# Will this change to a Trainium2 kernel pass its check?

The kernel runs 3 model parts in a row (pythia1b, helium, granmoe) on the 8 cores of one Trainium2 chip. It is written with Tile and Bass and kept as a source tree under src/, which a build step joins into one file. The check builds it, runs it in the instruction-level simulator with the race detector on, and compares the outputs with a reference. The source before the change passes.

## The change

~~~diff
--- a/src/common/fold.py
+++ b/src/common/fold.py
@@ -10,23 +10,26 @@
     pairs = recv.rearrange("p (q r) t -> p q r t", r=2)
     k.hold(k.dve, k.now("dve"))
     k.settle("dve", k.dve.tensor_tensor(tmp, pairs[:, 0], pairs[:, 1], ALU.add))
-    yield
     for q in range(2, CORES // 2):
         k.settle("dve", k.dve.tensor_tensor(tmp, tmp, pairs[:, q], ALU.add))
-        yield
     k.settle("dve", k.dve.tensor_tensor(tmp[:, 0, :], tmp[:, 0, :], tmp[:, 1, :], ALU.add))
-    yield
-def to_rows(k, own, pieces, bank, engine, *ready):
-    n = pieces[0][0].stop - pieces[0][0].start
-    k.bank(bank)
+def to_rows(k, own, pieces, bank, engines, *ready):
+    n, one = pieces[0][0].stop - pieces[0][0].start, len(set(engines)) == 1
+    banks = [bank if one else bank + m for m in range(len(pieces))]
+    for b in set(banks):
+        k.bank(b)
     k.hold(k.pe, *ready)
-    out = k.a.bf16(bank, n, len(pieces), 2, P)
-    for m, (tokens, _) in enumerate(pieces):
+    outs = [k.a.bf16(bank, n, len(pieces), 2, P)[:, m] if one else k.a.bf16(banks[m], n, 2, P) for m in range(len(pieces))]
+    turned, marks = [], []
+    for (tokens, _), out in zip(pieces, outs):
         for j in range(2):
-            last = k.pe.transpose(out[:, m, j, :], own[:, j, tokens], k.a["ident"])
-    on, copy = (k.dve, k.dve.tensor_copy) if engine == "dve" else (k.act, k.act.copy)
-    k.hold(on, k.done("pe", last))
-    marks = [k.done(engine, copy(piece.rearrange("p (q j) -> p j q", j=2), out[:, m])) for m, (_, piece) in enumerate(pieces)]
-    k.release(bank, marks[-1])
+            last = k.pe.transpose(out[:, j, :], own[:, j, tokens], k.a["ident"])
+        turned.append(k.done("pe", last))
+    for m, (_, piece) in enumerate(pieces):
+        on, copy = (k.dve, k.dve.tensor_copy) if engines[m] == "dve" else (k.act, k.act.copy)
+        k.hold(on, turned[-1 if one else m])
+        marks.append(k.done(engines[m], copy(piece.rearrange("p (q j) -> p j q", j=2), outs[m])))
+    for b in set(banks):
+        k.release(b, marks[-1] if one else marks[banks.index(b)])
     return marks
 
--- a/src/granmoe/body.py
+++ b/src/granmoe/body.py
@@ -1,4 +1,4 @@
-from itertools import chain, islice
+from itertools import islice
 from src.common.fold import to_rows
 from src.common.shapes import LATE
 from src.granmoe import attend, finish, project
@@ -6,13 +6,13 @@
 from src.helium import finish as h_finish
 from src.pythia1b import finish as p_finish
 from src.pythia1b import second
-FILL = (1, 5)
+FILL = (2, 4)
 def take(steps, n=99):
     for _ in islice(steps, n):
         pass
 def decode(k, lane_1):
     k.act.preload_act_table_set("natural_log_exp_and_others")
-    late, sums = second.down_late(k, (0, 1, 2, 3)), chain(h_finish.fold(k, 0), h_finish.fold(k, 1))
+    late = second.down_late(k, (0, 1, 2, 3))
     squared = project.inputs(k, 6)
     take(lane_1)
     h_body.send_lane(k, 1)
@@ -21,22 +21,19 @@
     take(late, FILL[0])
     project.keep(k, 5, projected)
     scored = attend.scores(k, 4)
-    take(sums, 2)
-    top = attend.top(k, 4, scored)
-    take(sums, 1)
-    powers = attend.powers(k, 4, top)
-    take(sums, 1)
+    powers = attend.powers(k, 4, attend.top(k, 4, scored))
     take(late, FILL[1])
     attend.sums(k, (6, 7), powers)
-    mixed = attend.mix(k, 5)
     take(late)
     k.late_parts = k.now("act")
+    mixed = attend.mix(k, 5)
+    folded = [h_finish.fold(k, 0, 0)]
     k.part_z = attend.output(k, 4, mixed)
-    take(sums)
+    folded.append(h_finish.fold(k, 1, 1))
+    halves = [(slice(96 * n, 96 * n + 96), k.a["piece_h"][:, n, :]) for n in range(2)]
+    k.pieces_h = to_rows(k, k.a["own_h"], halves, 2, ("act", "dve"), *folded)
     finish.residual(k, 6)
-def rows(k):
-    halves = [(slice(96 * n, 96 * n + 96), k.a["piece_h"][:, n, :]) for n in range(2)]
-    k.pieces_h = to_rows(k, k.a["own_h"], halves, 2, "dve", k.folded_h)
+def late_rows(k):
     folded = p_finish.fold_late(k, 5)
-    (k.piece_late,) = to_rows(k, k.a["own_late"], [(slice(0, LATE), k.a["piece_late"])], 3, "act", folded)
+    (k.piece_late,) = to_rows(k, k.a["own_late"], [(slice(0, LATE), k.a["piece_late"])], 7, ("act",), folded)
 
--- a/src/helium/body.py
+++ b/src/helium/body.py
@@ -24,7 +24,7 @@
         gate_up.join(k, f)
         if f == 0:
             halves = [(slice(96 * n, 96 * n + 96), k.a["piece_b"][:, n, :]) for n in range(2)]
-            k.pieces_b = to_rows(k, k.a["own_b"], halves, 1, "dve", k.folded_b)
+            k.pieces_b = to_rows(k, k.a["own_b"], halves, 1, ("dve", "dve"), k.folded_b)
         gate_up.scale(k, f + 2, filled if f == 0 else gate_up.single(k, f + 2))
     gate_up.join(k, 4)
     gate_up.join(k, 5)
@@ -47,5 +47,5 @@
     send = exchange.lane_of(k.a["send_h"], lane)
     exchange.scatter(k, f"part_h{lane}", send, k.a[f"recv_h{lane}"], k.now("act"), k.now("dve"), arrival(k, "gated"))
 def early_rows(k):
-    (k.piece_early,) = to_rows(k, k.a["own_early"], [(slice(0, EARLY), k.a["piece_early"])], 5, "act", k.folded_early)
+    (k.piece_early,) = to_rows(k, k.a["own_early"], [(slice(0, EARLY), k.a["piece_early"])], 5, ("act",), k.folded_early)
 
--- a/src/helium/finish.py
+++ b/src/helium/finish.py
@@ -1,10 +1,13 @@
 from src.common.exchange import arrival
-from src.common.fold import sum_parts
-from src.common.kit import ALU
-from src.common.shapes import HALF
-def fold(k, j):
-    k.hold(k.dve, arrival(k, f"part_h{j}"))
-    yield from sum_parts(k, k.a[f"recv_h{j}"])
-    parts = k.a["fold_tmp"][:, 0, :HALF]
-    k.folded_h = k.done("dve", k.dve.tensor_tensor(k.a["own_h"][:, j, :], parts, k.a["own_b"][:, j, :], ALU.add))
+from src.common.fold import add_parts
+from src.common.shapes import HALF, P
+def fold(k, j, bank):
+    k.bank(bank)
+    k.hold(k.pe, arrival(k, f"part_h{j}"))
+    out = k.a.f32(bank, P, HALF)
+    k.pe.matmul(out, k.a["ident"], k.a["own_b"][:, j, :], start=True, stop=False, skip_group_check=True)
+    k.hold(k.dve, add_parts(k, out, k.a[f"recv_h{j}"]))
+    mark = k.done("dve", k.dve.tensor_copy(k.a["own_h"][:, j, :], out))
+    k.release(bank, mark)
+    return mark
 
--- a/src/helium/gate_up.py
+++ b/src/helium/gate_up.py
@@ -1,5 +1,5 @@
 from src.common.kit import ACT, ALU
-from src.common.shapes import CORES, HALF
+from src.common.shapes import HALF
 from src.helium.config import tile_rows
 BANKS = (0, 2, 3, 4, 5, 6, 7)
 def _weights(k, name, i, lane, f):
@@ -10,26 +10,25 @@
     else:
         block, load = k.a["h_up_hi"][:, i - 6, :], k.loaded["h_up_hi0"]
     return block.rearrange("p (j c) -> p j c", j=2)[:, lane, 128 * f : 128 * f + tile_rows(f)], load
+ORDER = [(lane, i) for lane in range(2) for i in range(6)] + [(lane, i) for i in (6, 7) for lane in range(2)]
 def _product(k, f, which, lane, i):
     w, loaded = _weights(k, ("w_gate", "h_up")[which], i, lane, f)
     k.hold(k.pe, k.h_in_ready[lane, i], loaded)
-    out, first, last = k.a.f32(BANKS[f], tile_rows(f), 2, HALF)[:, which, :], (lane, i) == (0, 0), (lane, i) == (1, CORES - 1)
+    out, first, last = k.a.f32(BANKS[f], tile_rows(f), 2, HALF)[:, which, :], (lane, i) == ORDER[0], (lane, i) == ORDER[-1]
     return k.pe.matmul(out, w, k.a[f"h_in{lane}"][:, i, :], start=first and which == 0, stop=last, skip_group_check=True)
 def together(k, tiles):
     for f in tiles:
         k.bank(BANKS[f])
-    for lane in range(2):
-        for i in range(CORES):
-            for f in tiles:
-                for which in range(2):
-                    inst = _product(k, f, which, lane, i)
+    for lane, i in ORDER:
+        for f in tiles:
+            for which in range(2):
+                inst = _product(k, f, which, lane, i)
     return k.done("pe", inst)
 def single(k, f):
     k.bank(BANKS[f])
     for which in range(2):
-        for lane in range(2):
-            for i in range(CORES):
-                inst = _product(k, f, which, lane, i)
+        for lane, i in ORDER:
+            inst = _product(k, f, which, lane, i)
     return k.done("pe", inst)
 def scale(k, f, filled):
     rows = tile_rows(f)
--- a/src/pythia1b/finish.py
+++ b/src/pythia1b/finish.py
@@ -28,13 +28,11 @@
     return mark
 def fold_b(k, lane, bank, opened):
     k.hold(k.dve, arrival(k, f"part_b{lane}"))
-    for _ in sum_parts(k, k.a[f"recv_b{lane}"]):
-        pass
+    sum_parts(k, k.a[f"recv_b{lane}"])
     return _add(k, "b", lane, bank, k.a["fold_tmp"][:, 0, :HALF], opened)
 def fold_early(k, bank, opened):
     k.hold(k.dve, arrival(k, "part_early"))
-    for _ in sum_parts(k, k.a["recv_early"]):
-        pass
+    sum_parts(k, k.a["recv_early"])
     return [_add(k, "early", j, bank, k.a["fold_tmp"][:, 0, j * EARLY : (j + 1) * EARLY], opened) for j in range(2)][-1]
 def fold_late(k, bank):
     residual(k, "late", bank)
--- a/src/pythia1b/prompt.py
+++ b/src/pythia1b/prompt.py
@@ -8,13 +8,14 @@
     warm(k, 58)
     norm.emit(k)
     vectors.transpose_gains(k)
-    warm(k, 4)
-    vectors.transpose_others(k, (4, 5), lambda: warm(k, 4))
+    warm(k, 6)
+    vectors.transpose_others(k, (4, 5), lambda: warm(k, 6))
 def projections(k):
     filled = {}
     for n in spread.ROW_ORDER:
         for pair in range(2):
             filled[pair] = spread.transpose(k, n, pair)
+        warm(k, 9 if n == spread.ROW_ORDER[-1] else 4)
     for pair in range(8):
         spread.evacuate(k, pair, filled[pair])
         for d in (2 * pair, 2 * pair + 1):
--- a/src/schedule.py
+++ b/src/schedule.py
@@ -18,7 +18,7 @@
         layer_three(k)
         section.finish("x w_v w_q w_k h_a h_m", k.up_done)
         section.finish("w_gate h_up_lo h_up_hi", k.gate_up_done)
-        store.rows_landed(k, section, "rows_b", arrival(k, "x"))
+        store.rows_landed(k, section, "rows_b", arrival(k, "part_h1"))
         section.finish("rows_early", k.piece_early)
         section.finish("rows_h0 rows_h1", *k.pieces_h)
     store.prompt_b(k)
@@ -46,12 +46,11 @@
     k.hold(k.pool, k.softmax_done)
     project.clear(k)
     second.up_first_half(k)
-    k.stream.feed(h_load.up_high(k), k.up_done)
     second.down_second_half(k)
     second.turn_keys(k)
     k.folded_b = [second.gather_half_b(k, lane) for lane in range(2)][-1]
     prepare.repeat_keys(k)
-    rest = h_load.down(k) + g_load.past(k, "v_past", "v_stage") + g_load.output(k)
+    rest = h_load.up_high(k) + h_load.down(k) + g_load.past(k, "v_past", "v_stage") + g_load.output(k)
     k.stream.feed(rest, arrival(k, "y1"), sent(k, "y1"), k.keys_read)
     second.down_early(k, range(0, 8, 2))
     h_body.squares(k, 0)
@@ -78,7 +77,7 @@
     g_body.take(lane_1, 2)
     g_body.decode(k, lane_1)
     second.send_late(k, k.late_parts, arrival(k, "gated"))
-    g_body.rows(k)
+    g_body.late_rows(k)
     z = exchange.Job("z", [(lambda rank: k.a["recv_z"][:, rank, :], k.a["g_part"])], (k.part_z,), from_root=False)
     rows = [exchange.Job(f"rows_h{n}", [row_transfer(k.a["piece_h"][:, n, :], k.a[f"rows_h{n}"])], (k.pieces_h[n],)) for n in range(2)]
     late = exchange.Job("rows_late", [row_transfer(k.a["piece_late"], k.a["rows_late"])], (k.piece_late,))
~~~

## Review

The change moves the Helium fold onto PSUM banks 0 and 1, splits row turning over several banks, reorders weight streaming and changes a rows_landed mark. This read asks what the schedule issues, in which order, around those points before the change.

~~~text
$ cat -n src/schedule.py | sed -n '1,80p'
1	from src.common import consts, exchange, store, vectors
2	from src.common.exchange import arrival, row_transfer, sent
3	from src.granmoe import body as g_body
4	from src.granmoe import finish as g_finish
5	from src.granmoe import load as g_load
6	from src.granmoe import prepare
7	from src.granmoe import project
8	from src.helium import body as h_body
9	from src.helium import load as h_load
10	from src.pythia1b import load, prompt, second
11	def run(k):
12	    with k.open("constants", ends=("pool",)):
13	        consts.emit(k)
14	        prepare.constants(k)
15	    with k.open("stack") as section:
16	        layer_one(k)
17	        layer_two(k)
18	        layer_three(k)
19	        section.finish("x w_v w_q w_k h_a h_m", k.up_done)
20	        section.finish("w_gate h_up_lo h_up_hi", k.gate_up_done)
21	        store.rows_landed(k, section, "rows_b", arrival(k, "x"))
22	        section.finish("rows_early", k.piece_early)
23	        section.finish("rows_h0 rows_h1", *k.pieces_h)
24	    store.prompt_b(k)
25	    for rows, out in (("rows_early", store.prompt_early), ("rows_h0", store.helium_0), ("rows_h1", store.helium_1), ("rows_late", store.prompt_late)):
26	        with k.open(rows) as section:
27	            store.rows_landed(k, section, rows)
28	        out(k)
29	    with k.open("final"):
30	        g_finish.fold(k, 1)
31	        exchange.all_sent(k)
32	    store.decoded(k)
33	def layer_one(k):
34	    for sp_half, act_half in zip(load.prompt(k, 0), load.prompt(k, 1)):
35	        k.stream.load(k.sp, *sp_half)
36	        k.stream.load(k.act, *act_half)
37	    vectors.load_gains(k)
38	    vectors.load_small(k)
39	    k.stream.feed(load.projections(k) + load.up(k) + load.out(k))
40	    vectors.load_rest(k)
41	    k.stream.feed(g_load.projections(k) + g_load.past(k, "k_past", "k_past"))
42	    prompt.front(k)
43	    prompt.projections(k)
44	    k.stream.feed(h_load.gate(k) + h_load.up_low(k), k.k_filled)
45	    prompt.attention_and_up(k)
46	    k.hold(k.pool, k.softmax_done)
47	    project.clear(k)
48	    second.up_first_half(k)
49	    k.stream.feed(h_load.up_high(k), k.up_done)
50	    second.down_second_half(k)
51	    second.turn_keys(k)
52	    k.folded_b = [second.gather_half_b(k, lane) for lane in range(2)][-1]
53	    prepare.repeat_keys(k)
54	    rest = h_load.down(k) + g_load.past(k, "v_past", "v_stage") + g_load.output(k)
55	    k.stream.feed(rest, arrival(k, "y1"), sent(k, "y1"), k.keys_read)
56	    second.down_early(k, range(0, 8, 2))
57	    h_body.squares(k, 0)
58	    second.down_early(k, range(8, 16, 2))
59	    second.send_early(k)
60	    h_body.squares(k, 1)
61	def layer_two(k):
62	    h_body.inputs(k)
63	    h_body.gate_and_up(k)
64	    exchange.signal(k, "gated", k.gate_up_done)
65	    prepare.clear_parts(k)
66	    h_body.down_first(k)
67	    gated = arrival(k, "gated")
68	    jobs = [row_transfer(k.a["piece_b"][:, n, :], k.a["rows_b"][:, n]) for n in range(2)]
69	    exchange.to_root(k, [exchange.Job("rows_b", jobs, (*k.pieces_b, gated))])
70	    exchange.gather(k, "x", k.a["send_x"], k.a["recv_x"], k.shared, gated)
71	    h_body.early_rows(k)
72	    g_body.take(h_body.down_lane(k, 0))
73	    h_body.send_lane(k, 0)
74	    exchange.to_root(k, [exchange.Job("rows_early", [row_transfer(k.a["piece_early"], k.a["rows_early"])], (k.piece_early,))])
75	    prepare.sort_values(k)
76	def layer_three(k):
77	    lane_1 = h_body.down_lane(k, 1)
78	    g_body.take(lane_1, 2)
79	    g_body.decode(k, lane_1)
80	    second.send_late(k, k.late_parts, arrival(k, "gated"))
~~~

The result showed up_high fed at line 49 with k.up_done and rows_landed for rows_b at line 21 with arrival of x. This grep asks where the shared helpers for holds, banks, releases, streams, fold functions and row stores are defined over the whole of src/.

~~~text
$ grep -rnE '^ *def (hold|bank|release|done|now|settle|f32|bf16|feed|load|rows_landed|arrival|sum_parts|add_parts|to_rows|finish|open|warm|up_high|row_transfer|sent|scatter|to_root|gather)\b|add_parts|folded_h|h_up_hi|chain\(' src
src/schedule.py:20:        section.finish("w_gate h_up_lo h_up_hi", k.gate_up_done)
src/common/warm.py:2:def warm(k, count, bank=0):
src/common/kit.py:19:    def open(self, name, ends=("pe", "act", "dve")):
src/common/kit.py:21:    def hold(self, engine, *marks):
src/common/kit.py:23:    def done(self, engine, inst):
src/common/kit.py:25:    def settle(self, engine, inst):
src/common/kit.py:29:    def now(self, engine):
src/common/kit.py:31:    def bank(self, number):
src/common/kit.py:34:    def release(self, number, *marks):
src/common/arena.py:42:    def f32(self, bank, parts, *dims):
src/common/arena.py:46:    def bf16(self, bank, parts, *dims):
src/common/stream.py:7:    def load(self, queue, name, out, in_, *after):
src/common/stream.py:16:    def feed(self, loads, *after):
src/common/order.py:14:    def now(self):
src/common/order.py:22:    def finish(self, names, *marks):
src/common/order.py:63:def hold(k, engine, marks):
src/common/fold.py:3:def add_parts(k, out, recv):
src/common/fold.py:7:def sum_parts(k, recv):
src/common/fold.py:19:def to_rows(k, own, pieces, bank, engine, *ready):
src/common/exchange.py:24:def to_root(k, jobs):
src/common/exchange.py:52:def arrival(k, name):
src/common/exchange.py:54:def sent(k, name):
src/common/exchange.py:60:def scatter(k, name, send, recv, *after):
src/common/exchange.py:66:def gather(k, name, mine, every, *after):
src/common/exchange.py:68:def row_transfer(piece, rows):
src/common/store.py:4:def rows_landed(k, section, rows, *more):
src/pythia1b/finish.py:2:from src.common.fold import add_parts, sum_parts
src/pythia1b/finish.py:43:    k.hold(k.dve, add_parts(k, out, k.a["recv_late"]))
src/granmoe/body.py:15:    late, sums = second.down_late(k, (0, 1, 2, 3)), chain(h_finish.fold(k, 0), h_finish.fold(k, 1))
src/granmoe/body.py:39:    k.pieces_h = to_rows(k, k.a["own_h"], halves, 2, "dve", k.folded_h)
src/build.py:158:def load(name):
src/helium/plan.py:7:    ("h_up_hi", "w1", 49280, (P, 2, 2 * HIDDEN), BF16, "down_b", "gate_up"),
src/helium/finish.py:9:    k.folded_h = k.done("dve", k.dve.tensor_tensor(k.a["own_h"][:, j, :], parts, k.a["own_b"][:, j, :], ALU.add))
src/helium/load.py:13:def up_high(k):
src/helium/load.py:14:    return _blocks(k, "w_up", "h_up_hi", 6, 2)
src/helium/gate_up.py:11:        block, load = k.a["h_up_hi"][:, i - 6, :], k.loaded["h_up_hi0"]
~~~

The grep placed hold, done, settle, bank and release in src/common/kit.py, and h_up_hi at offset 49280 in src/helium/plan.py, written "down_b" to "gate_up". This read asks how kit.py guards banks and what hold, now and settle wait for.

~~~text
$ cat -n src/common/kit.py | sed -n '1,60p'
1	from concourse import mybir
2	from src.common.order import ENGINES, Bank, Count, Section, hold
3	from src.common.stream import Stream
4	ALU = mybir.AluOpType
5	ACT = mybir.ActivationFunctionType
6	class Kit:
7	    def __init__(self, tc, arena, ins, outs):
8	        self.tc, self.nc, self.a, self.ins, self.outs = tc, tc.nc, arena, ins, outs
9	        self.pe, self.act, self.dve = tc.nc.tensor, tc.nc.scalar, tc.nc.vector
10	        self.pool, self.sp = tc.nc.gpsimd, tc.nc.sync
11	        self.counts = {name: Count(self, "count_" + name) for name in ENGINES}
12	        self.banks = [Bank(b) for b in range(8)]
13	        self.section, self.seen = None, {}
14	        self.stream = Stream(self)
15	        self.small = {name: Count(self, "small_" + name, step=16) for name in ("gains", "trig", "biases", "rest")}
16	        self.loaded, self.ports, self.squared = {}, {}, ()
17	    def all_counts(self):
18	        return [*self.counts.values(), *self.stream.slots, *self.small.values()]
19	    def open(self, name, ends=("pe", "act", "dve")):
20	        return Section(self, name, ends)
21	    def hold(self, engine, *marks):
22	        hold(self, engine, marks)
23	    def done(self, engine, inst):
24	        return self.counts[engine].mark(inst)
25	    def settle(self, engine, inst):
26	        mark = self.done(engine, inst)
27	        self.hold(getattr(self, engine), mark)
28	        return mark
29	    def now(self, engine):
30	        return self.counts[engine].now()
31	    def bank(self, number):
32	        self.hold(self.pe, *self.banks[number].free)
33	        self.banks[number].free = ()
34	    def release(self, number, *marks):
35	        self.banks[number].free += marks
~~~

kit.py lines 31 to 35 show a bank hold waits only for the marks released since its last taking, and nothing checks a bank taken twice. This read asks whether add_parts issues its matmuls with an accumulation that stops, and what mark it returns to the DVE copy.

~~~text
$ cat -n src/common/fold.py | sed -n '1,35p'
1	from src.common.kit import ALU
2	from src.common.shapes import CORES, P
3	def add_parts(k, out, recv):
4	    for r in range(CORES):
5	        last = k.pe.matmul(out, k.a["ident"], recv[:, r, :], start=False, stop=r == CORES - 1, skip_group_check=True)
6	    return k.done("pe", last)
7	def sum_parts(k, recv):
8	    width = recv.shape[-1]
9	    tmp = k.a["fold_tmp"][:, :, :width]
10	    pairs = recv.rearrange("p (q r) t -> p q r t", r=2)
11	    k.hold(k.dve, k.now("dve"))
12	    k.settle("dve", k.dve.tensor_tensor(tmp, pairs[:, 0], pairs[:, 1], ALU.add))
13	    yield
14	    for q in range(2, CORES // 2):
15	        k.settle("dve", k.dve.tensor_tensor(tmp, tmp, pairs[:, q], ALU.add))
16	        yield
17	    k.settle("dve", k.dve.tensor_tensor(tmp[:, 0, :], tmp[:, 0, :], tmp[:, 1, :], ALU.add))
18	    yield
19	def to_rows(k, own, pieces, bank, engine, *ready):
20	    n = pieces[0][0].stop - pieces[0][0].start
21	    k.bank(bank)
22	    k.hold(k.pe, *ready)
23	    out = k.a.bf16(bank, n, len(pieces), 2, P)
24	    for m, (tokens, _) in enumerate(pieces):
25	        for j in range(2):
26	            last = k.pe.transpose(out[:, m, j, :], own[:, j, tokens], k.a["ident"])
27	    on, copy = (k.dve, k.dve.tensor_copy) if engine == "dve" else (k.act, k.act.copy)
28	    k.hold(on, k.done("pe", last))
29	    marks = [k.done(engine, copy(piece.rearrange("p (q j) -> p j q", j=2), out[:, m])) for m, (_, piece) in enumerate(pieces)]
30	    k.release(bank, marks[-1])
31	    return marks
~~~

The grep showed src/granmoe/body.py chaining the two Helium folds at line 15 and calling to_rows at line 39. This read asks for the order of bank users in decode before the change.

~~~text
$ cat -n src/granmoe/body.py | sed -n '1,45p'
1	from itertools import chain, islice
2	from src.common.fold import to_rows
3	from src.common.shapes import LATE
4	from src.granmoe import attend, finish, project
5	from src.helium import body as h_body
6	from src.helium import finish as h_finish
7	from src.pythia1b import finish as p_finish
8	from src.pythia1b import second
9	FILL = (1, 5)
10	def take(steps, n=99):
11	    for _ in islice(steps, n):
12	        pass
13	def decode(k, lane_1):
14	    k.act.preload_act_table_set("natural_log_exp_and_others")
15	    late, sums = second.down_late(k, (0, 1, 2, 3)), chain(h_finish.fold(k, 0), h_finish.fold(k, 1))
16	    squared = project.inputs(k, 6)
17	    take(lane_1)
18	    h_body.send_lane(k, 1)
19	    project.root(k, 7, squared)
20	    projected = project.products(k, 5)
21	    take(late, FILL[0])
22	    project.keep(k, 5, projected)
23	    scored = attend.scores(k, 4)
24	    take(sums, 2)
25	    top = attend.top(k, 4, scored)
26	    take(sums, 1)
27	    powers = attend.powers(k, 4, top)
28	    take(sums, 1)
29	    take(late, FILL[1])
30	    attend.sums(k, (6, 7), powers)
31	    mixed = attend.mix(k, 5)
32	    take(late)
33	    k.late_parts = k.now("act")
34	    k.part_z = attend.output(k, 4, mixed)
35	    take(sums)
36	    finish.residual(k, 6)
37	def rows(k):
38	    halves = [(slice(96 * n, 96 * n + 96), k.a["piece_h"][:, n, :]) for n in range(2)]
39	    k.pieces_h = to_rows(k, k.a["own_h"], halves, 2, "dve", k.folded_h)
40	    folded = p_finish.fold_late(k, 5)
41	    (k.piece_late,) = to_rows(k, k.a["own_late"], [(slice(0, LATE), k.a["piece_late"])], 3, "act", folded)
~~~

The bank users of late and early down parts lie in src/pythia1b/second.py according to the calls in schedule.py and src/granmoe/body.py. This read asks what y1, up_done and down_late wait for and release.

~~~text
$ cat -n src/pythia1b/second.py | sed -n '1,75p'
1	from src.common import exchange
2	from src.common.exchange import arrival, both_lanes, lane_of
3	from src.common.shapes import EARLY, HALF
4	from src.granmoe import prepare
5	from src.pythia1b import finish, mlp
6	RESIDUAL_BANK = 1
7	KEY_BANKS = (0, 2, 3, 4)
8	EARLY_TOKENS, LATE_TOKENS = slice(0, EARLY), slice(EARLY, HALF)
9	def up_first_half(k):
10	    for f, bank in enumerate((4, 5, 1, 6, 7, 0, 2, 3)):
11	        mlp.gelu(k, f, 0, bank, mlp.up(k, f, 0, bank))
12	    k.up_done = k.now("pe")
13	    for _ in prepare.fold_weights(k):
14	        pass
15	    k.weights_folded = k.now("dve")
16	def down_second_half(k):
17	    for lane in range(2):
18	        for i in range(8):
19	            d = 2 * i + lane
20	            mlp.down_tiles(k, [d], 1, slice(0, HALF), 4 + i % 4, k.a["send_b"][:, d : d + 1, :])
21	        exchange.scatter(k, f"part_b{lane}", lane_of(k.a["send_b"], lane), k.a[f"recv_b{lane}"], k.now("act"))
22	        if lane == 0:
23	            k.opened_b = finish.residual(k, "b", RESIDUAL_BANK)
24	def turn_keys(k):
25	    transposed = [prepare.transpose_keys(k, group, bank) for group, bank in enumerate(KEY_BANKS)]
26	    k.hold(k.dve, k.weights_folded)
27	    k.hold(k.act, k.weights_folded)
28	    for group, bank in enumerate(KEY_BANKS):
29	        prepare.keep_keys(k, group, bank, transposed[group], ("dve", "act")[group % 2])
30	    k.keys_made = (k.now("dve"), k.now("act"))
31	def gather_half_b(k, lane):
32	    folded = finish.fold_b(k, lane, RESIDUAL_BANK, k.opened_b)
33	    exchange.gather(k, f"y{lane}", k.a["own_b"][:, lane, :], k.a[f"recv_y{lane}"], folded, arrival(k, f"part_b{lane}"))
34	    return folded
35	def down_early(k, tiles):
36	    for d in tiles:
37	        mlp.down_tiles(k, [d, d + 1], 0, EARLY_TOKENS, (5, 6, 7, 4)[d // 2 % 4], k.a["send_early"][:, d : d + 2, :])
38	def send_early(k):
39	    exchange.scatter(k, "part_early", both_lanes(k.a["send_early"]), k.a["recv_early"], k.now("act"))
40	def down_late(k, banks):
41	    for n, bank in enumerate(banks):
42	        d = 4 * n
43	        yield from mlp.down_steps(k, range(d, d + 4), 0, LATE_TOKENS, bank, k.a["send_late"][:, d : d + 4, :], step=2)
44	def send_late(k, *after):
45	    exchange.scatter(k, "part_late", both_lanes(k.a["send_late"]), k.a["recv_late"], *after)
46	    k.down_done = k.now("pe")
~~~

The order of Helium's lanes, sends and banks decides what is on PE before the fold. This read asks for the banks of down_lane.

~~~text
$ cat -n src/helium/body.py | sed -n '1,55p'
1	from src.common import exchange
2	from src.common.exchange import arrival, sent
3	from src.common.fold import to_rows
4	from src.common.shapes import EARLY
5	from src.helium import down, gate_up, norm
6	from src.pythia1b import finish
7	DOWN_BANKS = (0, 1, 2, 3)
8	def squares(k, lane):
9	    norm.squares(k, lane, sent(k, "part_b0"), sent(k, "part_b1"))
10	def inputs(k):
11	    k.h_in_ready = {}
12	    for lane in range(2):
13	        norm.scale_input(k, lane)
14	    norm.add_squares(k)
15	def gate_and_up(k):
16	    k.joined, k.gated = [None] * 7, [None] * 7
17	    k.act.preload_act_table_set("natural_log_exp_and_others")
18	    filled = gate_up.together(k, (0, 1, 2))
19	    norm.root(k, 1)
20	    k.act.preload_act_table_set("silu_and_others")
21	    gate_up.scale(k, 0, filled)
22	    gate_up.scale(k, 1, filled)
23	    for f in range(4):
24	        gate_up.join(k, f)
25	        if f == 0:
26	            halves = [(slice(96 * n, 96 * n + 96), k.a["piece_b"][:, n, :]) for n in range(2)]
27	            k.pieces_b = to_rows(k, k.a["own_b"], halves, 1, "dve", k.folded_b)
28	        gate_up.scale(k, f + 2, filled if f == 0 else gate_up.single(k, f + 2))
29	    gate_up.join(k, 4)
30	    gate_up.join(k, 5)
31	    gate_up.scale(k, 6, gate_up.single(k, 6))
32	    gate_up.join(k, 6)
33	    k.gate_up_done = k.now("pe")
34	def down_first(k):
35	    for d in (0, 1):
36	        down.product(k, d, DOWN_BANKS[d], range(6))
37	    for d in range(8):
38	        bank = DOWN_BANKS[d % 4]
39	        down.keep_part(k, d, bank, down.product(k, d, bank, range(6, 7) if d < 2 else range(7)), "act")
40	    k.folded_early = finish.fold_early(k, 4, finish.residual(k, "early", 4))
41	def down_lane(k, lane):
42	    for n, d in enumerate(range(8 + lane, 16, 2)):
43	        bank = DOWN_BANKS[n % 4]
44	        down.keep_part(k, d, bank, down.product(k, d, bank, range(7)), "dve" if n % 2 else "act")
45	        yield
46	def send_lane(k, lane):
47	    send = exchange.lane_of(k.a["send_h"], lane)
48	    exchange.scatter(k, f"part_h{lane}", send, k.a[f"recv_h{lane}"], k.now("act"), k.now("dve"), arrival(k, "gated"))
49	def early_rows(k):
50	    (k.piece_early,) = to_rows(k, k.a["own_early"], [(slice(0, EARLY), k.a["piece_early"])], 5, "act", k.folded_early)
~~~

This read of src/pythia1b/mlp.py asks how down_late releases banks 0 to 3, which the changed fold and to_rows now take.

~~~text
$ cat -n src/pythia1b/mlp.py | sed -n '1,50p'
1	from src.common.kit import ACT
2	from src.common.shapes import HALF, P, TILES, by_tile
3	from src.pythia1b.config import HID_TILES, LANES
4	from src.pythia1b.plan import B_UP
5	HIDDEN_OF = ("hid_a", "hid_b")
6	def tokens_of(half):
7	    return slice(half * HALF, (half + 1) * HALF)
8	def up(k, f, half, bank):
9	    w = by_tile(k.a["w_up"], LANES)
10	    k.bank(bank)
11	    out = k.a.f32(bank, P, HALF)
12	    for d in range(TILES):
13	        k.hold(k.pe, k.loaded[f"w_up{d // 4}"], k.h_m_ready[d])
14	        cols = w[:, d, :].rearrange("p (q g) -> p g q", g=HID_TILES)[:, f, :]
15	        last = k.pe.matmul(out, cols, k.a["h_m"][:, d, tokens_of(half)], start=d == 0, stop=d == TILES - 1)
16	    return k.done("pe", last)
17	def gelu(k, f, half, bank, filled):
18	    k.hold(k.act, filled)
19	    out, bias = k.a.f32(bank, P, HALF), k.a["bias"][:, B_UP + f : B_UP + f + 1]
20	    hid = k.a[HIDDEN_OF[half]][:, f, :]
21	    k.hid_ready[half, f] = k.done("act", k.act.activation(hid, out, ACT.Gelu_apprx_tanh, bias=bias, scale=1.0))
22	    k.release(bank, k.hid_ready[half, f])
23	def down(k, d, half, tokens, out, start=True):
24	    i, j = divmod(d, 2)
25	    there = slice(half * HALF + tokens.start, half * HALF + tokens.stop)
26	    parts = [("w_o", k.mixed, k.a["w_o"][:, e, :], k.a["mix_t"][:, e, there]) for e in range(2)]
27	    for f in range(HID_TILES):
28	        parts.append((f"w_down{f // 2}", k.hid_ready[half, f], k.a["w_down"][:, f, :], k.a[HIDDEN_OF[half]][:, f, tokens]))
29	    for n, (name, ready, w, moving) in enumerate(parts):
30	        k.hold(k.pe, k.loaded[name], ready)
31	        cols = w.rearrange("p (i q j) -> p i j q", i=8, j=2)[:, i, j, :]
32	        last = k.pe.matmul(out, cols, moving, start=start and n == 0, stop=n == len(parts) - 1, skip_group_check=not start)
33	    return last
34	def down_steps(k, tiles, half, tokens, bank, send, step):
35	    k.bank(bank)
36	    out = k.a.f32(bank, P, len(tiles), tokens.stop - tokens.start)
37	    for n, d in enumerate(tiles):
38	        last = down(k, d, half, tokens, out[:, n, :], start=n == 0)
39	        if n == len(tiles) - 1:
40	            k.hold(k.act, k.done("pe", last))
41	            k.release(bank, k.done("act", k.act.copy(send, out)))
42	        if n % step == step - 1:
43	            yield
44	def down_tiles(k, tiles, half, tokens, bank, send):
45	    for _ in down_steps(k, tiles, half, tokens, bank, send, 1):
46	        pass
~~~

The lines show down_late steps of two tiles in banks 0 to 3, each released at mlp.py line 41, so FILL (2, 4) also completes three banks. This read asks whether attend relied on settled sums for its own vector order.

~~~text
$ cat -n src/granmoe/attend.py | sed -n '1,80p'
1	from concourse import bass_isa, mybir
2	from src.common.kit import ACT, ALU
3	from src.common.shapes import P
4	from src.granmoe.config import LANES, NEW, PADDED, PAIRS, ROWS, SCORE_SCALE, SEQS
5	def rows_of(lane):
6	    return ROWS if lane < LANES - 1 else NEW + 1
7	def scores(k, bank):
8	    k.bank(bank)
9	    k.hold(k.pe, k.q_ready)
10	    out = k.a.f32(bank, P, LANES, 48)
11	    for lane in range(LANES):
12	        if lane == LANES - 1:
13	            k.hold(k.pe, k.key_ready)
14	        for pair in range(PAIRS):
15	            q = k.a["g_q"][:, pair, :, :].rearrange("p a g -> p (a g)")
16	            keys = k.a["keys_t"][:, pair, ROWS * lane : ROWS * lane + P]
17	            last = k.pe.matmul(out[:, lane, 4 * pair : 4 * pair + 4], keys, q, start=True, stop=True)
18	    return k.done("pe", last)
19	def top(k, bank, scored):
20	    out, top = k.a.f32(bank, P, LANES, 48), k.a["g_top"]
21	    k.hold(k.dve, scored)
22	    over_lanes = k.dve.tensor_reduce(top[:, 0, :], out.rearrange("p l n -> p n l"), axis=mybir.AxisListType.X, op=ALU.max)
23	    k.hold(k.pool, k.done("dve", over_lanes))
24	    return k.done("pool", k.pool.partition_all_reduce(top[:, 1, :], top[:, 0, :], P, bass_isa.ReduceOp.max))
25	def powers(k, bank, found):
26	    out, diff = k.a.f32(bank, P, LANES, 48), k.a["g_diff"]
27	    k.hold(k.dve, found)
28	    every = k.a["g_top"][:, 1, :].unsqueeze(1).broadcast_to([P, LANES, 48])
29	    subtracted = k.done("dve", k.dve.tensor_tensor(diff, out, every, ALU.subtract))
30	    k.release(bank, subtracted)
31	    k.hold(k.act, subtracted)
32	    return k.done("act", k.act.activation(k.a["g_p"], diff, ACT.Exp, scale=SCORE_SCALE))
33	def sums(k, banks, powers):
34	    for bank in banks:
35	        k.bank(bank)
36	    k.hold(k.pe, powers)
37	    p, total, new = k.a["g_p"], k.a.f32(banks[0], P, 48), k.a.f32(banks[1], P, 48)
38	    for lane in range(LANES):
39	        rows = rows_of(lane)
40	        last = k.pe.matmul(total, k.a["ones"][:rows, :], p[:rows, lane, :], start=lane == 0, stop=lane == LANES - 1)
41	    summed = k.done("pe", last)
42	    weighed = k.done("pe", k.pe.matmul(new, k.a["pick_new"], p[: NEW + 1, LANES - 1, :], start=True, stop=True))
43	    tmp = k.a["g_tmp"]
44	    k.hold(k.dve, summed)
45	    k.settle("dve", k.dve.reciprocal(tmp[:, 0, :], total))
46	    k.dve.tensor_tensor(tmp[:, 0, :], tmp[:, 0, :], k.a["parity"].rearrange("p r a g -> p (r a g)"), ALU.mult)
47	    k.hold(k.dve, weighed)
48	    v = k.a["g_v"].unsqueeze(2).broadcast_to([P, SEQS, 2])
49	    both = k.dve.tensor_tensor(tmp[:, 1, :].rearrange("p (t g) -> p t g", g=2), new.rearrange("p (t g) -> p t g", g=2), v, ALU.mult)
50	    ready = k.done("dve", both)
51	    for bank in banks:
52	        k.release(bank, ready)
53	def mix(k, bank):
54	    k.bank(bank)
55	    k.hold(k.pe, k.values_made)
56	    out, p = k.a.f32(bank, P, 48), k.a["g_p"]
57	    for pair in range(PAIRS):
58	        for lane in range(LANES):
59	            v, weights = k.a["v_past"][:, lane, P * pair : P * (pair + 1)], p[:ROWS, lane, 4 * pair : 4 * pair + 4]
60	            last = k.pe.matmul(out[:, 4 * pair : 4 * pair + 4], v, weights, start=lane == 0, stop=lane == LANES - 1)
61	    tmp = k.a["g_tmp"]
62	    k.hold(k.dve, k.done("pe", last), k.now("dve"))
63	    added = k.settle("dve", k.dve.tensor_tensor(tmp[:, 2, :], tmp[:, 1, :], out, ALU.add))
64	    k.release(bank, added)
65	    mixed = k.a["g_mix"][:, :PAIRS].rearrange("p r a g -> p (r a g)")
66	    return k.done("dve", k.dve.tensor_tensor(mixed, tmp[:, 2, :], tmp[:, 0, :], ALU.mult))
67	def output(k, bank, mixed):
68	    k.bank(bank)
69	    k.hold(k.pe, mixed, *k.stream.marks("g_wo"))
70	    out = k.a.f32(bank, P, 256)
71	    for i in range(4):
72	        for g in range(2):
73	            weights = k.a["g_mix"][:, :, :, g].rearrange("p r a -> p (r a)")
74	            rows, w = out[PADDED * i : PADDED * (i + 1), :], k.a["g_wo"][:, g, 256 * i : 256 * i + 256]
75	            last = k.pe.matmul(rows, weights, w, start=g == 0, stop=g == 1)
76	    k.hold(k.act, k.done("pe", last))
77	    kept = k.done("act", k.act.copy(k.a["g_part"], out))
78	    k.release(bank, kept)
79	    return kept
~~~

attend.py lines 45 and 62 hold DVE's own count. The change puts attend.output between the two folds in decode, and to_rows between the second fold and residual. This read asks which engines and holds project.inputs, root, products and keep use.

~~~text
$ cat -n src/granmoe/project.py | sed -n '1,60p'
1	from src.common.exchange import arrival
2	from src.common.kit import ALU
3	from src.common.norms import inverse_root
4	from src.common.shapes import CORES, P
5	from src.granmoe.config import PAIRS, PAST, SEQS, TILES, WIDTH
6	def by_group(ap):
7	    return ap.rearrange("p g (r a) -> p r a g", a=2)
8	def clear(k):
9	    k.pool.memset(k.a["g_x"], 0.0)
10	    k.cleared = k.settle("pool", k.pool.memset(k.a["g_mix"], 0.0))
11	def inputs(k, bank):
12	    k.bank(bank)
13	    out = k.a.f32(bank, P, TILES * SEQS)
14	    for j in range(2):
15	        lane = out.rearrange("p (i j t) -> p j i t", i=4, j=2)[:, j]
16	        k.pe.matmul(lane, k.a["ident"], k.a[f"recv_y{j}"][:, 0:4, 168:192], start=j == 0, stop=False, skip_group_check=True)
17	    k.hold(k.pe, arrival(k, "x"))
18	    for r in range(CORES):
19	        last = k.pe.matmul(out, k.a["ident"], k.a["recv_x"][:, r, :], start=False, stop=r == CORES - 1, skip_group_check=True)
20	    x = k.a["g_x"][:, :, :SEQS]
21	    k.hold(k.dve, k.done("pe", last), k.cleared)
22	    k.x_ready = k.done("dve", k.dve.tensor_copy(x, out.rearrange("p (d t) -> p d t", t=SEQS)))
23	    k.release(bank, k.x_ready)
24	    k.hold(k.dve, k.x_ready)
25	    return k.done("dve", k.dve.tensor_tensor(k.a["g_sq"], x, x, ALU.mult))
26	def root(k, bank, squared):
27	    k.bank(bank)
28	    k.hold(k.pe, squared)
29	    out = k.a.f32(bank, P, SEQS)
30	    for d in range(TILES):
31	        last = k.pe.matmul(out, k.a["ones"], k.a["g_sq"][:, d, :], start=d == 0, stop=d == TILES - 1)
32	    k.hold(k.act, k.done("pe", last))
33	    rooted = inverse_root(k, k.a["g_root"], out, WIDTH, k.a["eps"])
34	    k.release(bank, rooted)
35	    k.hold(k.dve, rooted)
36	    root = k.a["g_root"].rearrange("p (r a) -> p r a", a=2).unsqueeze(3).broadcast_to([P, PAIRS, 2, 2])
37	    k.settle("dve", k.dve.tensor_tensor(k.a["g_mask"], k.a["parity"], root, ALU.mult))
38	def products(k, bank):
39	    k.bank(bank)
40	    k.hold(k.pe, k.x_ready)
41	    out = k.a.f32(bank, P, 4, SEQS)
42	    for slot, w in enumerate((k.a["f_q"][:, :, 0, :], k.a["f_q"][:, :, 1, :], k.a["f_k"], k.a["f_v"])):
43	        for d in range(TILES):
44	            last = k.pe.matmul(out[:, slot, :], w[:, d, :], k.a["g_x"][:, d, :SEQS], start=d == 0, stop=d == TILES - 1)
45	    return k.done("pe", last)
46	def keep(k, bank, projected):
47	    out, mask = k.a.f32(bank, P, 4, SEQS), k.a["g_mask"]
48	    k.hold(k.dve, projected)
49	    k.q_ready = k.done("dve", k.dve.tensor_tensor(k.a["g_q"], by_group(out[:, 0:2, :]), mask, ALU.mult))
50	    k.hold(k.dve, k.keys_repeated)
51	    key = out[:, 2, :].rearrange("p (r a) -> p r a", a=2)
52	    k.settle("dve", k.dve.tensor_tensor(k.a["g_ktmp"], key, mask[:, :, :, 0], ALU.mult))
53	    k.key_ready = k.done("dve", k.dve.tensor_tensor(k.a["keys_t"][:, :, PAST], k.a["g_ktmp"][:, :, 0], k.a["g_ktmp"][:, :, 1], ALU.add))
54	    k.release(bank, k.done("dve", k.dve.tensor_tensor(k.a["g_v"], out[:, 3, :], k.a["g_root"], ALU.mult)))
~~~

Placement of own_b, fold_tmp and the tiles sharing bytes with h_up_hi at w1 49280 is still open. This grep asks for the plan rows of the other models in the zones w1, act and const.

~~~text
$ grep -rnE '^    \("[a-z_0-9]+", "(w1|const|act)", ' src
src/common/consts.py:9:    ("ident", "const", 1856, (P, P), BF16, "front", "final"),
src/common/consts.py:10:    ("ones", "const", 2112, (P, P), BF16, "front", "final"),
src/common/consts.py:11:    ("causal", "const", 2368, (P, P), BF16, "front", "final"),
src/common/consts.py:12:    ("turn", "const", 2624, (64, 64), BF16, "front", "final"),
src/common/consts.py:13:    ("eps", "const", 2752, (P, 1), F32, "front", "final"),
src/common/consts.py:14:    ("eps_ln", "const", 2784, (P, 1), F32, "front", "final"),
src/pythia1b/plan.py:4:    ("x", "w1", 0, (P, 3, 2048), BF16, "front", "front"),
src/pythia1b/plan.py:5:    ("w_v", "w1", 12288, (P, 2, 2048), BF16, "front", "qk"),
src/pythia1b/plan.py:6:    ("w_q", "w1", 20480, (P, 2, 2048), BF16, "front", "qk"),
src/pythia1b/plan.py:7:    ("w_k", "w1", 28672, (P, 2, 2048), BF16, "front", "qk"),
src/pythia1b/plan.py:8:    ("h_a", "w1", 36864, (P, TILES, T), BF16, "front", "qk"),
src/pythia1b/plan.py:9:    ("h_m", "w1", 49280, (P, TILES, T), BF16, "front", "up"),
src/pythia1b/plan.py:13:    ("hid_b", "act", 0, (P, 8, HALF), BF16, "attend", "down_b"),
src/pythia1b/plan.py:14:    ("hid_a", "act", 3072, (P, 8, HALF), BF16, "up", "decode"),
src/pythia1b/plan.py:15:    ("q_t", "act", 6144, (P, 2, T), BF16, "qk", "attend"),
src/pythia1b/plan.py:16:    ("k_t", "act", 7680, (P, 2, T), BF16, "qk", "attend"),
src/pythia1b/plan.py:17:    ("trig_raw", "act", 9216, (48, 2, 8, 32), BF16, "front", "front"),
src/pythia1b/plan.py:18:    ("junk", "act", 12288, (P, 2048), BF16, "front", "front"),
src/pythia1b/plan.py:19:    ("v_r", "act", 13824, (P, 3, OWN), BF16, "qk", "attend"),
src/pythia1b/plan.py:20:    ("probs", "act", 11520, (P, 3, T), BF16, "attend", "attend"),
src/pythia1b/plan.py:21:    ("probs_t", "act", 9216, (P, 3, T), BF16, "attend", "attend"),
src/pythia1b/plan.py:22:    ("mix_t", "act", 15360, (P, 2, T), BF16, "attend", "decode"),
src/pythia1b/plan.py:23:    ("rope_tab", "act", 16896, (64, 2, T), BF16, "front", "attend"),
src/pythia1b/plan.py:24:    ("rope_tmp", "act", 18432, (64, 2, T), F32, "attend", "attend"),
src/pythia1b/plan.py:25:    ("x_own", "act", 66176, (P, 3, OWN), BF16, "front", "decode"),
src/pythia1b/plan.py:26:    ("send_b", "act", 21504, (P, TILES, HALF), BF16, "down_b", "down_a"),
src/pythia1b/plan.py:27:    ("recv_b0", "act", 27648, (P, 8, HALF), BF16, "front", "down_a"),
src/pythia1b/plan.py:28:    ("recv_b1", "act", 30720, (P, 8, HALF), BF16, "front", "down_a"),
src/pythia1b/plan.py:29:    ("recv_y0", "act", 6144, (P, 8, HALF), BF16, "down_b", "decode"),
src/pythia1b/plan.py:30:    ("recv_y1", "act", 9216, (P, 8, HALF), BF16, "down_b", "decode"),
src/pythia1b/plan.py:31:    ("send_early", "w1", 56832, (P, TILES, EARLY), BF16, "down_b", "hdown"),
src/pythia1b/plan.py:32:    ("recv_early", "act", 16896, (P, 8, 2 * EARLY), BF16, "down_b", "hdown"),
src/pythia1b/plan.py:33:    ("send_late", "w1", 26624, (P, TILES, LATE), BF16, "hdown", "decode"),
src/pythia1b/plan.py:34:    ("recv_late", "w1", 42496, (P, 8, 2 * LATE), BF16, "hdown", "decode"),
src/pythia1b/plan.py:35:    ("own_b", "const", 4096, (P, 2, HALF), BF16, "down_b", "decode"),
src/pythia1b/plan.py:36:    ("own_early", "const", 4864, (P, 2, EARLY), BF16, "hdown", "decode"),
src/pythia1b/plan.py:37:    ("own_late", "const", 5376, (P, 2, LATE), BF16, "decode", "decode"),
src/pythia1b/plan.py:38:    ("fold_tmp", "act", 12288, (P, 2, 2 * EARLY), F32, "down_b", "decode"),
src/pythia1b/plan.py:39:    ("piece_b", "act", 67712, (96, 2, OWN), BF16, "gate_up", "hdown"),
src/pythia1b/plan.py:40:    ("piece_early", "w1", 37376, (P, OWN), BF16, "hdown", "decode"),
(106 lines in all)
~~~

h_m shares w1 49280 with h_up_hi. The changed rows_landed mark and sum_parts have other users to check. This grep asks for the users of sum_parts, keys_read, folded_b, rows_b and x arrivals over the whole of src/.

~~~text
$ grep -rnE 'sum_parts|to_rows\(|keys_read|folded_b|"rows_b"|arrival\(k, "x"\)|g_body\.rows|CORES\b.*gate|recv_x|"v_stage"|"f_(q|k|v)"|"wq|"k_past"' src
src/schedule.py:21:        store.rows_landed(k, section, "rows_b", arrival(k, "x"))
src/schedule.py:41:    k.stream.feed(g_load.projections(k) + g_load.past(k, "k_past", "k_past"))
src/schedule.py:52:    k.folded_b = [second.gather_half_b(k, lane) for lane in range(2)][-1]
src/schedule.py:54:    rest = h_load.down(k) + g_load.past(k, "v_past", "v_stage") + g_load.output(k)
src/schedule.py:55:    k.stream.feed(rest, arrival(k, "y1"), sent(k, "y1"), k.keys_read)
src/schedule.py:68:    jobs = [row_transfer(k.a["piece_b"][:, n, :], k.a["rows_b"][:, n]) for n in range(2)]
src/schedule.py:69:    exchange.to_root(k, [exchange.Job("rows_b", jobs, (*k.pieces_b, gated))])
src/schedule.py:70:    exchange.gather(k, "x", k.a["send_x"], k.a["recv_x"], k.shared, gated)
src/schedule.py:81:    g_body.rows(k)
src/common/fold.py:7:def sum_parts(k, recv):
src/common/fold.py:19:def to_rows(k, own, pieces, bank, engine, *ready):
src/common/store.py:11:    _rows(k, k.outs[0][HALF:, :].rearrange("(n p) d -> p n d", p=96), k.a["rows_b"])
src/pythia1b/plan.py:42:    ("rows_b", "w1", 14336, (96, 2, 2048), BF16, "hdown", "final"),
src/pythia1b/finish.py:2:from src.common.fold import add_parts, sum_parts
src/pythia1b/finish.py:31:    for _ in sum_parts(k, k.a[f"recv_b{lane}"]):
src/pythia1b/finish.py:36:    for _ in sum_parts(k, k.a["recv_early"]):
src/granmoe/body.py:39:    k.pieces_h = to_rows(k, k.a["own_h"], halves, 2, "dve", k.folded_h)
src/granmoe/body.py:41:    (k.piece_late,) = to_rows(k, k.a["own_late"], [(slice(0, LATE), k.a["piece_late"])], 3, "act", folded)
src/granmoe/project.py:17:    k.hold(k.pe, arrival(k, "x"))
src/granmoe/project.py:19:        last = k.pe.matmul(out, k.a["ident"], k.a["recv_x"][:, r, :], start=False, stop=r == CORES - 1, skip_group_check=True)
src/granmoe/project.py:42:    for slot, w in enumerate((k.a["f_q"][:, :, 0, :], k.a["f_q"][:, :, 1, :], k.a["f_k"], k.a["f_v"])):
src/granmoe/plan.py:6:    ("k_past", "act", 36864, (ROWS, SEQS, LANES * HEAD), BF16, "front", "down_b"),
src/granmoe/plan.py:7:    ("v_stage", "act", 36864, (ROWS, SEQS, LANES * HEAD), BF16, "down_a", "decode"),
src/granmoe/plan.py:15:    ("f_q", "act", 57984, (P, TILES, 2, 2 * HEAD), BF16, "front", "decode"),
src/granmoe/plan.py:16:    ("f_k", "act", 62080, (P, TILES, 2 * HEAD), BF16, "front", "decode"),
src/granmoe/plan.py:17:    ("f_v", "act", 64128, (P, TILES, 2 * HEAD), BF16, "front", "decode"),
src/granmoe/prepare.py:16:    k.hold(k.pe, k.loaded["k_past"])
src/granmoe/prepare.py:22:                keys = k.a["k_past"][:, b, HEAD * lane : HEAD * (lane + 1)]
src/granmoe/prepare.py:25:    k.keys_read = k.done("pe", last)
src/granmoe/prepare.py:26:    return k.keys_read
src/granmoe/prepare.py:39:    k.hold(k.dve, k.loaded["v_stage"], k.gate_up_done)
src/granmoe/prepare.py:41:        source = k.a["v_stage"].rearrange("p b (l e) -> p l b e", l=LANES)[:, lane]
src/granmoe/prepare.py:62:        yield from _turned(k, k.a["g_wq"][:, :, g * HEAD : (g + 1) * HEAD], k.a["f_q"][:, :, g, :])
src/granmoe/prepare.py:63:    yield from _turned(k, k.a["g_wk"], k.a["f_k"])
src/granmoe/prepare.py:64:    yield from _gained(k, k.a["g_wv"], k.a["f_v"])
src/helium/body.py:27:            k.pieces_b = to_rows(k, k.a["own_b"], halves, 1, "dve", k.folded_b)
src/helium/body.py:50:    (k.piece_early,) = to_rows(k, k.a["own_early"], [(slice(0, EARLY), k.a["piece_early"])], 5, "act", k.folded_early)
src/helium/plan.py:20:    ("recv_x", "w1", 22528, (P, 8, 192), BF16, "hdown", "decode"),
src/helium/finish.py:2:from src.common.fold import sum_parts
src/helium/finish.py:7:    yield from sum_parts(k, k.a[f"recv_h{j}"])
~~~

project.py line 17 has PE wait for x, and keys_read is a PE count later than up_done. The code of norm.scale_input and down.keep_part was not read. The question left is whether the changed kernel passes.

## Verdict

1. The Helium fold moves from DVE to PE banks 0 and 1. down_late frees them by ACT marks (mlp.py 41), waited for by k.bank. PE waited for folded_b in src/helium/body.py 27, and now waits for each part_h arrival; part_h0 is sent in layer_two (schedule.py 73) and part_h1 earlier in decode (src/granmoe/body.py 18). add_parts gives DVE its mark.
2. Row turning takes banks 2 and 3, also freed by down_late, and late rows bank 7, freed at attend.py 52. FILL (2, 4) still totals six steps. ACT now writes half of piece_h, after the PE transposes, which waited for the DVE marks of both folds; each rows_h job waits for its own mark.
3. Removed sums carried DVE waits. attend.py 23 to 27 passes DVE's later count through pool and back, covering g_v; lines 45 and 62 wait again.
4. h_up_hi shares w1 49280 with h_m. Its load waited for up_done; keys_read is a later PE count, so it still covers those reads. y1 is sent before.
5. ORDER keeps the first start and last stop in gate_up.py. norm.scale_input was not read, a small open risk.
6. For rows_b, part_h1 replaces x, which PE still awaits in project.py 17. The heaviest risk, the bank reuse, is closed by lines read.

Forecast: passes.

## The check

~~~text
tile_stack_pythia1b_helium_granmoe.py: 42 modules, 1569 lines
Relative error of output 0 in the simulator: 4.123e-03
Relative error of output 1 in the simulator: 4.886e-03
Relative error of output 2 in the simulator: 4.890e-03
1 passed
~~~

## What the pass rests on

The changed kernel passed with relative errors of 4.123e-03, 4.886e-03 and 4.890e-03. The fold moved the arrival wait for the part_h tensors from DVE to PE in src/helium/finish.py. Does the check fail, and with which message, when PE no longer waits for that arrival before its matmuls read recv_h0 and recv_h1?

In src/helium/finish.py the hold of k.pe on arrival of part_h0 and part_h1 orders the remote DMA writes into recv_h0 and recv_h1 before the matmuls of add_parts, which now read them on PE. The DVE wait of the old fold is gone, and the lines read in decode give PE an arrival wait only for x, whose gather is issued before both scatters. Without the hold, PE should read recv_h with no order after the writes; likely the data has landed by then, so that the race detector reports it.

~~~diff
--- a/src/helium/finish.py
+++ b/src/helium/finish.py
@@ -3,7 +3,7 @@
 from src.common.shapes import HALF, P
 def fold(k, j, bank):
     k.bank(bank)
-    k.hold(k.pe, arrival(k, f"part_h{j}"))
+    arrival(k, f"part_h{j}")
     out = k.a.f32(bank, P, HALF)
     k.pe.matmul(out, k.a["ident"], k.a["own_b"][:, j, :], start=True, stop=False, skip_group_check=True)
     k.hold(k.dve, add_parts(k, out, k.a[f"recv_h{j}"]))
~~~

Data race: the build succeeds, then the detector raises RaceCondition between a PE matmul reading recv_h0, or recv_h1, and the remote DMA write of that tensor.

~~~text
tile_stack_pythia1b_helium_granmoe.py: 42 modules, 1569 lines
E   concourse.bass_interp.WorkerRaceCondition: Worker process crashed during simulation: 1 (exit code 1), 2 (exit code 1), 3 (exit code 1), 4 (exit code 1), 5 (exit code 1), 6 (exit code 1), 7 (exit code 1), 8 (exit code 1)
E   Worker 1 raised bass_rust.RaceCondition: Multi-core race on timed_kernel/recv_h0_3193: prior op issued by core 0, current op issued by core 0 (detected on core 0)
E   READ(timed_kernel/recv_h0_3193) without proper synchronization with prior op WRITE(timed_kernel/recv_h0_3193) that updates arrived_part_h0 to 4, but this READ only waited on arrived_part_h0 >= 0.
E   Prior Instruction I-3196 :  PL RemoteDMABroadcastHostgenTriggerAnt wait:S[count_dve]>=117 out=[dt.bfloat16@timed_kernel/recv_h0_3193_set:[[1536, 128], [1, 1536]]] in=[dt.bfloat16@timed_kernel/send_h_2110_set:[[3072, 128], [384, 8], [1, 192]]] contiguous_bytes=384 remote_sem=134 remote_sem_name=arrived_part_h0 local_sem_update=SyncUpdate(sync_type='semaphore', id=135, ant_name='sent_part_h0', update_mode='sem-add-imm', update_value=16, update_reg=None) src_stride_d=768 src_stride_i=262144 src_stride_j=0 dst_stride_s=384 dst_stride_i=262144 dst_stride_j=0 dim_i=128 dim_j=1 dst_shared=False cce=0 cce_dtype=0 replica_group_size=8 port_peer_only=False  layer=timed_kernel
E   Current Instruction I-4189 :  PE Matmult out=[dt.float32@bank0_set:[[512, 128], [1, 192]]] in=[dt.bfloat16@timed_kernel/recv_h0_3193_set:[[1536, 128], [1, 192]], dt.bfloat16@timed_kernel/ident_97_set:[[128, 128], [1, 128]]] start_tensor_calc=False stop_tensor_calc=False tile_size=(128, 128) tile_position=(0, 0)  layer=timed_kernel
E   Prior WRITE AP: PhysicalAccessPattern(ap=[[1536, 128], [1, 192]], offset=0, dtype=dt.bfloat16, dynamic_ap_info=None, memref='timed_kernel/recv_h0_3193', memsetref='timed_kernel/recv_h0_3193_set', shape_register=None, bass_ap=None)
E   Current READ AP: PhysicalAccessPattern(ap=[[1536, 128], [1, 192]], offset=0, dtype=dt.bfloat16, dynamic_ap_info=None, memref='timed_kernel/recv_h0_3193', memsetref='timed_kernel/recv_h0_3193_set', shape_register=None, bass_ap=None)
E   Shadow view of prior WRITE:906
E   Shadow view of current READ:906
E   Prior Instruction Traceback:
E     File "test_sim_stack_pythia1b_helium_granmoe.py", line 1161, in test_tile_stack_pythia1b_helium_granmoe
E       _rtest()
E     File "test_sim_stack_pythia1b_helium_granmoe.py", line 867, in test_tile_stack_pythia1b_helium_granmoe
E       _ret = tile_stack_pythia1b_helium_granmoe_kernel(tc, ins, outs)
E     File "src/main.py:23, in tile_stack_pythia1b_helium_granmoe_kernel
E       schedule__run(k)
E     File "src/schedule.py:17, in schedule__run
E       schedule__layer_two(k)
E     File "src/schedule.py:72, in schedule__layer_two
E       helium_body__send_lane(k, 0)
E     File "src/helium/body.py:48, in helium_body__send_lane
E       common_exchange__scatter(k, f"part_h{lane}", send, k.a[f"recv_h{lane}"], k.now("act"), k.now("dve"), common_exchange__arrival(k, "gated"))
E     File "src/common/exchange.py:61, in common_exchange__scatter
E       common_exchange___send(k, name, recv, send, after, rearrange="R p S t -> S p R t")
E     File "src/common/exchange.py:17, in common_exchange___send
E       inst = k.pool.remote_dma_broadcast_einops(out, in_, port.arrived, port.sent, **pattern)
E     File "concourse/bass.py", line 830, in remote_dma_broadcast_einops
E   Current Instruction Traceback:
E     File "test_sim_stack_pythia1b_helium_granmoe.py", line 1161, in test_tile_stack_pythia1b_helium_granmoe
E       _rtest()
E     File "test_sim_stack_pythia1b_helium_granmoe.py", line 867, in test_tile_stack_pythia1b_helium_granmoe
E       _ret = tile_stack_pythia1b_helium_granmoe_kernel(tc, ins, outs)
E     File "src/main.py:23, in tile_stack_pythia1b_helium_granmoe_kernel
E       schedule__run(k)
E     File "src/schedule.py:18, in schedule__run
E       schedule__layer_three(k)
E     File "src/schedule.py:78, in schedule__layer_three
E       granmoe_body__decode(k, lane_1)
E     File "src/granmoe/body.py:30, in granmoe_body__decode
...
E     File "src/common/fold.py:5, in common_fold__add_parts
E       last = k.pe.matmul(out, k.a["ident"], recv[:, r, :], start=False, stop=r == common_shapes__CORES - 1, skip_group_check=True)
E   caused by RuntimeError: in instruction I-4189: OpDebugInfo(OpDebugInfoData { op_name: None, tensorizer_id: None, filename: Some("tile_stack_pythia1b_helium_granmoe.py"), lineno: Some(486), bass_funcname: Some("common_fold__add_parts"), kernel_name: Some("test_tile_stack_pythia1b_helium_granmoe:timed_kernel"), 
E   (The other workers' errors are in this exception's `raised`, and on stderr.)
1 failed
~~~

## Why

In src/helium/finish.py the change has the fold read recv_h0 and recv_h1 on PE instead of DVE, and the arrival wait moves with the reading: k.pe is held on part_h0 or part_h1 before add_parts issues its matmuls. The changed kernel passed. With that hold removed, worker 1 raised RaceCondition: a PE matmul read recv_h0 with arrived_part_h0 waited on only to 0, while the prior remote write updates it to 4. The runs do not isolate recv_h1, whose hold went in the same edit, nor the reuse of banks 0 to 3 and 7, the later h_up_hi load or the new ORDER. In both passing versions the engine that summed recv_h0, DVE before and PE after, itself waited for part_h0 to arrive, and the version without PE's wait raced.

Read before the verdict: src/schedule.py:1-80, src/common/kit.py:1-60, src/common/fold.py:1-35, src/granmoe/body.py:1-45, src/pythia1b/second.py:1-75, src/helium/body.py:1-55, src/pythia1b/mlp.py:1-50, src/granmoe/attend.py:1-80, src/granmoe/project.py:1-60.
